# Will this change to a Trainium2 kernel pass its check?

The kernel runs 3 model parts in a row (vitl, musicgen, llama1b) on the 8 cores of one Trainium2 chip. It is written with Tile and Bass and kept as a source tree under src/, which a build step joins into one file. The check builds it, runs it in the instruction-level simulator with the race detector on, and compares the outputs with a reference. The source before the change passes.

## The change

~~~diff
--- a/src/common/consts.py
+++ b/src/common/consts.py
@@ -33,8 +33,10 @@
     for name in ("picks", "pick16", "odd", "own"):
         t = v.memset(c[name][:], 0.0)
     t.then_inc(s.dve, 1)
-    v.wait_ge(s.dve, n.dve + 2)
-    v.wait_ge(s.gp, n.gp + 2)
+    return n._replace(gp=n.gp + 3, dve=n.dve + 2)
+def build_picks(k, n):
+    nc, c, s = k.nc, k.sb, k.s
+    v = nc.vector
     with nc.allow_low_precision("sums of one 1 and zeros"):
         for i in range(NT):
             v.reduce_sum(c["picks"][:, i, J * i : J * i + J], c["ident"][:].rearrange("p (r j) -> p j r", j=J), axis=AX.X)
@@ -43,5 +45,5 @@
         src = c["ident"][:, 64 * h : 64 * h + 32].rearrange("p (i j o) -> p i j o", i=2, o=2)[:, :, :, 1]
         t = v.tensor_copy(c["odd"][:, h, :16].rearrange("p (i j) -> p i j", j=8), src)
     t.then_inc(s.dve, 1)
-    return n._replace(gp=n.gp + 3, dve=n.dve + 3)
+    return n._replace(dve=n.dve + 1)
 
--- a/src/common/mlp.py
+++ b/src/common/mlp.py
@@ -5,7 +5,7 @@
 DOWN = (7, 1, 2, 3, 4, 5)
 def up(k, n, w, first, parts, piece, leave):
     nc, sb, s = k.nc, k.sb, k.s
-    warm.idle(k, 14)
+    warm.idle(k, 8)
     nc.tensor.wait_ge(s.dve, n.dve)
     for a in range(2):
         slot = (piece + a) % AG_SLOTS
@@ -26,17 +26,24 @@
     nc, sb, s = k.nc, k.sb, k.s
     for load in range(first, first + parts):
         nc.tensor.wait_ge(s.load[load % RING], 16 * (load // RING + 1))
-    nc.tensor.wait_ge(*hidden)
     if tell:
         nc.gpsimd.wait_ge(s.pe, n.pe)
         exchange.tell(k, s.ag_free, release=[sb[f"ag{piece_in % AG_SLOTS}"][:], sb[f"ag{(piece_in + 1) % AG_SLOTS}"][:]])
         n = n._replace(tx=n.tx + 1)
+    def product(i, h, m):
+        return nc.tensor.matmul(k.ps[:, DOWN[2 * i + h], :], lhsT=sb["hid"][:, m, 128 * i : 128 * i + 128], rhs=sb[w][:, m, HALF * h : HALF * h + HALF], start=m == 0, stop=m == 3)
+    for h in range(2):
+        for m in range(3):
+            if h == 0:
+                nc.tensor.wait_ge(*hidden(m))
+            product(0, h, m)
+    nc.tensor.wait_ge(*hidden(3))
     for i in range(NT):
         for h in range(2):
+            for m in range(3 if i == 0 else 0, 4):
+                t = product(i, h, m)
+            t.then_inc(s.pe, 1)
             bank = k.ps[:, DOWN[2 * i + h], :]
-            for m in range(4):
-                t = nc.tensor.matmul(bank, lhsT=sb["hid"][:, m, 128 * i : 128 * i + 128], rhs=sb[w][:, m, HALF * h : HALF * h + HALF], start=m == 0, stop=m == 3)
-            t.then_inc(s.pe, 1)
             engine, copy, sem = (nc.vector, nc.vector.tensor_copy, s.dve) if h == 0 else (nc.scalar, nc.scalar.copy, s.act)
             engine.wait_ge(s.pe, n.pe + 2 * i + h + 1)
             copy(sb["part"][:, i, HALF * h : HALF * h + HALF], bank).then_inc(sem, 1)
@@ -47,7 +54,7 @@
             nc.gpsimd.wait_ge(s.rs_free, 16 * ((piece + i) // RS_SLOTS))
         exchange.scatter(k, sb[f"rs{slot}"][:], sb["part"][:, i, :], s.rs[slot], "R (S j) c -> S (R j) c")
     nc.tensor.wait_ge(s.dve, n.dve + 1)
-    warm.idle(k, 12)
+    warm.idle(k, 6)
     return n._replace(pe=n.pe + 6, act=n.act + 3, dve=n.dve + 3, tx=n.tx + 3)
 def collect(k, n, piece, tell):
     nc, sb, s = k.nc, k.sb, k.s
--- a/src/common/norm_rows.py
+++ b/src/common/norm_rows.py
@@ -29,7 +29,7 @@
     nc.gpsimd.tensor_tensor(mv[low, 3:4], mv[low, 2:3], sb["neghalf"][low, :], ALU.pow).then_inc(s.gp, 1)
     for a in range(2):
         nc.tensor.matmul(k.ps[:, 1 + a, 0:256], lhsT=shift, rhs=sb["sel8"][:, 2 * a : 2 * a + 2, :, :].rearrange("q k n l -> q (k n l)"), start=True, stop=False)
-    warm.idle(k, 9)
+    warm.idle(k, 6)
     nc.tensor.wait_ge(s.dve, n.dve + 7)
     for a in range(2):
         for b in range(2):
--- a/src/common/qkv.py
+++ b/src/common/qkv.py
@@ -1,6 +1,6 @@
 from src.common.sems import RING
 from src.common.shapes import ACT, ALU, KT, T, natural
-def run(k, n, w, first, rhs, order, when, bias=None):
+def run(k, n, w, first, rhs, order, when, banks, bias=None):
     nc, sb, s = k.nc, k.sb, k.s
     for j, name in enumerate(w):
         nc.tensor.wait_ge(s.load[(first + j) % RING], 16 * ((first + j) // RING + 1))
@@ -8,7 +8,7 @@
             if j == 0:
                 for sem, value in when.get(kk, ()):
                     nc.tensor.wait_ge(sem, value)
-            src, acc = rhs(kk), k.ps[:, 4 + j, :T]
+            src, acc = rhs(kk), k.ps[:, banks[j], :T]
             if len(src.shape) > 2:
                 acc = natural(acc)
             t = nc.tensor.matmul(acc, lhsT=sb[name][:, kk, :], rhs=src, start=a == 0, stop=a == KT - 1)
@@ -23,10 +23,10 @@
     nc.scalar.wait_ge(s.pe, n.pe + 1)
     for h in range(2):
         H = slice(64 * h, 64 * h + 64)
-        leave("act", sb["q2"][H, h, :], k.ps[H, 4, :T], 0, H).then_inc(s.act, 1)
+        leave("act", sb["q2"][H, h, :], k.ps[H, banks[0], :T], 0, H).then_inc(s.act, 1)
     nc.vector.wait_ge(s.pe, n.pe + 2)
-    leave("dve", sb["kT"][:], k.ps[:, 5, :T], 1, slice(0, 128)).then_inc(s.dve, 1)
+    leave("dve", sb["kT"][:], k.ps[:, banks[1], :T], 1, slice(0, 128)).then_inc(s.dve, 1)
     nc.scalar.wait_ge(s.pe, n.pe + 3)
-    leave("act", sb["vT"][:], k.ps[:, 6, :T], 2, slice(0, 128)).then_inc(s.act, 1)
+    leave("act", sb["vT"][:], k.ps[:, banks[2], :T], 2, slice(0, 128)).then_inc(s.act, 1)
     return n._replace(pe=n.pe + 3, act=n.act + 3, dve=n.dve + 1)
 
--- a/src/llama1b/config.py
+++ b/src/llama1b/config.py
@@ -1,5 +1,5 @@
 EPS = 1e-6
-GATE, UP, DOWN = 28, 32, 36
+GATE, UP, DOWN = 36, 44, 52
 VEC = 4
 SLOTS, OUT = 128, 96
 CHUNKS = 4
--- a/src/llama1b/down.py
+++ b/src/llama1b/down.py
@@ -9,7 +9,7 @@
     slot = lambda c: sb[f"rs{cfg.REDUCE + c // 2}"][:, HALF * (c % 2) : HALF * (c % 2) + HALF]
     for c in range(cfg.CHUNKS):
         nc.tensor.matmul(k.ps[32 * c : 32 * c + 32, 0, :], lhsT=sb["odd"][:, c % 2, :], rhs=sb["y1"][:], start=True, stop=False)
-    for load in range(cfg.DOWN, cfg.DOWN + 4):
+    for load in range(cfg.DOWN, cfg.DOWN + 8):
         nc.tensor.wait_ge(s.load[load % RING], 16 * (load // RING + 1))
     nc.tensor.wait_ge(s.dve, n.dve)
     for c in range(cfg.CHUNKS):
--- a/src/llama1b/gate_up.py
+++ b/src/llama1b/gate_up.py
@@ -9,27 +9,25 @@
         engine.wait_ge(s.dve, n.dve)
         engine.tensor_tensor(sb[f"lh{half}"][:], sb["lhall"][:], g, ALU.mult).then_inc(sem, 1)
     slots = lambda t: t.rearrange("p r (i j) -> p i r j", i=2)
-    for m in range(8):
-        for up in range(2):
-            acc = k.ps[:, 3 + 2 * (m % 2) + up, 0:128]
-            if m == 0:
-                for load in range(cfg.UP if up else cfg.GATE, (cfg.UP if up else cfg.GATE) + 4):
+    acc = lambda up, m: k.ps[:, 3 + 2 * up + m % 2, 128 * (m // 2) : 128 * (m // 2) + 128]
+    for up, (w, first) in enumerate((("l_wgate", cfg.GATE), ("l_wup", cfg.UP))):
+        for m in range(8):
+            if m >= 2:
+                nc.tensor.wait_ge(*((s.dve, n.dve + m) if up else (s.act, n.act + m - 1)))
+            for kk in range(16):
+                if m == 0 and kk % 2 == 0:
+                    load = first + kk // 2
                     nc.tensor.wait_ge(s.load[load % RING], 16 * (load // RING + 1))
-            if m >= 2 and not up:
-                nc.tensor.wait_ge(s.dve, n.dve + m)
-            for kk in range(16):
                 if m == 0 and not up and kk % 8 == 0:
                     nc.tensor.wait_ge(*((s.gp, n.gp + 1) if kk else (s.dve, n.dve + 1)))
-                t = nc.tensor.matmul(acc.rearrange("p (i r j) -> p i r j", i=2, r=8), lhsT=sb["l_wup" if up else "l_wgate"][:, kk, 128 * m : 128 * m + 128],
+                t = nc.tensor.matmul(acc(up, m).rearrange("p (i r j) -> p i r j", i=2, r=8), lhsT=sb[w][:, kk, 128 * m : 128 * m + 128],
                                      rhs=slots(sb[f"lh{kk // 8}"][:, :, kk % 8, :]), start=kk == 0, stop=kk == 15)
             t.then_inc(s.pe, 1)
-        gate, up_acc = (k.ps[:, 3 + 2 * (m % 2) + up, 0:128] for up in range(2))
-        nc.scalar.wait_ge(s.pe, n.pe + 2 * m + 1)
-        if m >= 2:
-            nc.scalar.wait_ge(s.dve, n.dve + m)
-        nc.scalar.activation(sb["sl"][:, m % 2, :], gate, ACT.Silu).then_inc(s.act, 1)
-        nc.vector.wait_ge(s.pe, n.pe + 2 * m + 2)
+    for m in range(8):
+        nc.scalar.wait_ge(s.pe, n.pe + m + 1)
+        nc.scalar.activation(sb["sl"][:, m, :], acc(0, m), ACT.Silu).then_inc(s.act, 1)
+        nc.vector.wait_ge(s.pe, n.pe + 8 + m + 1)
         nc.vector.wait_ge(s.act, n.act + m + 1)
-        nc.vector.tensor_tensor(sb["hidT"][:, m, :], up_acc, sb["sl"][:, m % 2, :], ALU.mult).then_inc(s.dve, 1)
+        nc.vector.tensor_tensor(sb["hidT"][:, m, :], acc(1, m), sb["sl"][:, m, :], ALU.mult).then_inc(s.dve, 1)
     return n._replace(pe=n.pe + 16, act=n.act + 8, dve=n.dve + 9, gp=n.gp + 1)
 
--- a/src/llama1b/norm.py
+++ b/src/llama1b/norm.py
@@ -30,7 +30,7 @@
     v.tensor_copy(mv[up, 3:4], mv[low, 3:4]).then_inc(s.dve, 1)
     v.wait_ge(s.dve, n.dve + 6)
     v.tensor_scalar(sb["scale"][:, 0:32].rearrange("p (h t) -> p h t", h=2), sb["odd"][:, :, :16], mv[:, 3:4], None, ALU.mult).then_inc(s.dve, 1)
-    warm.idle(k, 10)
+    warm.idle(k, 6)
     nc.tensor.wait_ge(s.dve, n.dve + 7)
     for q in range(4):
         t = nc.tensor.matmul(k.ps[:, 1, 32 * q : 32 * q + 32], lhsT=y1[:, 128 * q : 128 * q + 128], rhs=sb["scale"][:, 0:32], start=True, stop=True)
--- a/src/llama1b/plan.py
+++ b/src/llama1b/plan.py
@@ -7,14 +7,14 @@
     "l_wgate": ([128, 16, 1024], BF, 0), "l_wup": ([128, 16, 1024], BF, 32 * KB), "l_wdn": ([128, 8, 2048], BF, 64 * KB)}
 FRONT, FRONT_END = arena.stack(plan.LAYERS, [
     ("lh", [128, KT, 16], BF), ("lhall", [128, CORES, KT, 16], BF), ("lh0", [128, CORES, KT, 16], BF), ("lh1", [128, CORES, KT, 16], BF),
-    ("sl", [128, 2, 128], BF), ("hidT", [128, 8, 128], BF), ("fin", [128, HALF], BF)])
+    ("sl", [128, 8, 128], BF), ("hidT", [128, 8, 128], BF), ("fin", [128, HALF], BF)])
 BACK, BACK_END = arena.stack(plan.TABLE["q2"][2], [("lpart", [128, 2048], BF), *((f"y2_{c}", [128, HALF], BF) for c in range(cfg.CHUNKS))])
 assert BACK_END <= plan.TABLE["rec"][2]
 GAIN, END = arena.stack(plan.LAYERS + 21 * KB, [("gv", [16, 128], BF), ("gcol", [128, 16], FP)])
 TABLE = WEIGHTS | FRONT | BACK | GAIN
 def loads(k):
     rows = ((cfg.GATE, "l_wgate", "gate"), (cfg.UP, "l_wup", "up"), (cfg.DOWN, "l_wdn", "down"))
-    return [x for at, name, c in rows for x in parts(at, k.sb[name][:], tiles(k.io["llama1b_w_" + c]), 4)]
+    return [x for at, name, c in rows for x in parts(at, k.sb[name][:], tiles(k.io["llama1b_w_" + c]), 8)]
 def vectors(k):
     return [(k.sb["gv"][:], k.io["llama1b_g_m"].rearrange("(k p) -> k p", p=128))]
 
--- a/src/musicgen/attention.py
+++ b/src/musicgen/attention.py
@@ -4,8 +4,8 @@
 from src.musicgen import config as cfg
 def run(k, n):
     s, sb = k.s, k.sb
-    warm.idle(k, 14)
-    n = qkv.run(k, n, ("m_wq", "m_wk", "m_wv"), cfg.WQ, lambda kk: tile(k, cfg.GATHER_IN, kk), PIECE_TILES[0] + PIECE_TILES[1], arrivals(k, cfg.GATHER_IN))
+    warm.idle(k, 8)
+    n = qkv.run(k, n, ("m_wq", "m_wk", "m_wv"), cfg.WQ, lambda kk: tile(k, cfg.GATHER_IN, kk), PIECE_TILES[0] + PIECE_TILES[1], arrivals(k, cfg.GATHER_IN), (4, 5, 6))
     n = attend.run(k, n, causal=True)
     k.nc.gpsimd.wait_ge(s.dve, n.dve)
     exchange.scatter(k, sb["mixall1"][:, :384].rearrange("p (r l) -> p r l", r=8), sb["mixT"][:], s.mix[1], "R p S t -> S p R t")
--- a/src/musicgen/config.py
+++ b/src/musicgen/config.py
@@ -1,7 +1,7 @@
 EPS = 1e-5
 MK = 6
-MEM, WCK, WCV = 8, 9, 10
-WQ, WO, WCQ, WCO, WUP, WDN = 15, 18, 20, 22, 24, 26
+MEM, WCK, WCV = 10, 11, 12
+WQ, WO, WCQ, WCO, WUP, WDN = 17, 20, 24, 28, 32, 34
 VEC = 3
 GATHER_IN, GATHER_MLP, REDUCE = 2, 4, 3
 
--- a/src/musicgen/cross.py
+++ b/src/musicgen/cross.py
@@ -7,7 +7,7 @@
     nc, sb, s = k.nc, k.sb, k.s
     nc.tensor.wait_ge(s.act, n.act - 1)
     nc.tensor.wait_ge(s.dve, n.dve - 1)
-    for load in (cfg.WCQ, cfg.WCQ + 1):
+    for load in range(cfg.WCQ, cfg.WCQ + 4):
         nc.tensor.wait_ge(s.load[load % RING], 16 * (load // RING + 1))
     for r in range(CORES):
         for a, kk in enumerate(ORDER):
--- a/src/musicgen/mlp.py
+++ b/src/musicgen/mlp.py
@@ -8,7 +8,7 @@
         nc.scalar.wait_ge(s.pe, n.pe + m + 1)
         nc.scalar.activation(sb["hid"][:, m, :], k.ps[:, 3 + m, :T], ACT.Gelu_apprx_tanh).then_inc(s.act, 1)
     n = mlp.up(k, n, "m_wup", cfg.WUP, 2, cfg.GATHER_MLP, leave)._replace(act=n.act + 4)
-    n = mlp.down(k, n, "m_wdn", cfg.WDN, 2, cfg.REDUCE, (s.act, n.act), piece_in=cfg.GATHER_MLP, tell=False)
+    n = mlp.down(k, n, "m_wdn", cfg.WDN, 2, cfg.REDUCE, lambda m: (s.act, n.act - 3 + m), piece_in=cfg.GATHER_MLP, tell=False)
     nc.scalar.preload_act_table(ACT.Silu)
     return n
 
--- a/src/musicgen/plan.py
+++ b/src/musicgen/plan.py
@@ -22,9 +22,9 @@
             Load(cfg.WCK, sb["m_wck"][:], tiles(io["musicgen_w_ck"])), Load(cfg.WCV, sb["m_wcv"][:], tiles(io["musicgen_w_cv"]))]
 def loads(k):
     sb, io = k.sb, k.io
-    two = lambda at, c: parts(at, sb["m_w" + c][:], tiles(io["musicgen_w_" + {"up": "up", "dn": "down"}.get(c, c)]), 2)
+    some = lambda at, c, count: parts(at, sb["m_w" + c][:], tiles(io["musicgen_w_" + {"dn": "down"}.get(c, c)]), count)
     out = [Load(cfg.WQ + j, sb["m_w" + c][:], tiles(io["musicgen_w_" + c])) for j, c in enumerate("qkv")]
-    return out + two(cfg.WO, "o") + two(cfg.WCQ, "cq") + two(cfg.WCO, "co") + two(cfg.WUP, "up") + two(cfg.WDN, "dn")
+    return out + some(cfg.WO, "o", 4) + some(cfg.WCQ, "cq", 4) + some(cfg.WCO, "co", 4) + some(cfg.WUP, "up", 2) + some(cfg.WDN, "dn", 2)
 def vectors(k):
     io, sb, out = k.io, k.sb, []
     for i, c in enumerate("acm"):
--- a/src/musicgen/project.py
+++ b/src/musicgen/project.py
@@ -4,7 +4,7 @@
     nc, s, sb = k.nc, k.s, k.sb
     rows.residual(k, ["y0"])
     nc.tensor.wait_ge(s.mix[1], 16)
-    n = rows.project(k, n, "mixall1", "m_wo", cfg.WO, 2)
+    n = rows.project(k, n, "mixall1", "m_wo", cfg.WO, 4)
     src = k.ps[:, rows.BANK, :]
     n = norm_rows.run(k, n, src, (s.pe, n.pe), cfg.EPS, sb["gain2"][:], sb["shift2"][:], sb["mine0"])
     nc.scalar.wait_ge(s.dve, n.dve - 3)
--- a/src/musicgen/project_cross.py
+++ b/src/musicgen/project_cross.py
@@ -5,7 +5,7 @@
     nc, s, sb = k.nc, k.s, k.sb
     rows.residual(k, ["hi", "lo"])
     nc.tensor.wait_ge(s.dve, n.dve)
-    n = rows.project(k, n, "cmix", "m_wco", cfg.WCO, 2)
+    n = rows.project(k, n, "cmix", "m_wco", cfg.WCO, 4)
     src = k.ps[:, rows.BANK, :]
     n = norm_rows.run(k, n, src, (s.pe, n.pe), cfg.EPS, sb["gain3"][:], sb["shift3"][:], sb["mine1"])
     n = send(k, n, "mine1", cfg.GATHER_MLP)
--- a/src/schedule.py
+++ b/src/schedule.py
@@ -17,28 +17,28 @@
     nc, s = k.nc, k.s
     with section(k, "vitl", s.done[0]):
         nc.scalar.preload_act_table_set(EXP_LN)
-        stream.issue(k, w[0:8])
+        stream.issue(k, w[0:10])
         stream.vectors(k, nc.scalar, v_cfg.VEC_IN, v_plan.vectors_in(k))
         n = consts.build(k, n)
         nc.scalar.wait_ge(s.dve, 2)
         stream.vectors(k, nc.scalar, v_cfg.VEC_OWN, own_rows(k))
         stream.vectors(k, nc.scalar, v_cfg.VEC_MID, v_plan.vectors_mid(k))
         nc.tensor.wait_ge(s.dve, 1)
-        warm.idle(k, 24)
+        warm.idle(k, 16)
         n = v_norm.run(k, n)
         nc.gpsimd.wait_ge(s.pe, n.pe)
         exchange.tell(k, s.entered, release=[k.sb["x"][:], k.sb["xn"][:]])
         n = n._replace(tx=1)
-        stream.issue(k, w[8:15], after=[(s.pe, n.pe)])
+        stream.issue(k, w[10:20], after=[(s.pe, n.pe)])
         n = v_attention.run(k, n)
         n = m_source.run(k, n)
-        warm.idle(k, 8)
-        stream.issue(k, w[15:19], after=[(s.mix[0], 16)])
+        warm.idle(k, 4)
+        stream.issue(k, w[20:22], after=[(s.mix[0], 16)])
         stream.vectors(k, nc.sync, m_cfg.VEC, m_plan.vectors(k))
         n = v_project.run(k, n)
-        stream.issue(k, w[19:21], after=[(s.ag[1], 16)])
+        stream.issue(k, w[22:25], after=[(s.ag[1], 16)])
         n = v_mlp.run(k, n)
-        stream.issue(k, w[21:22], after=[(s.rs[2], 16)])
+        stream.issue(k, w[25:26], after=[(s.rs[2], 16)])
         n = v_out.run(k, n)
         close(k, n)
     return n
@@ -46,20 +46,21 @@
     nc, s = k.nc, k.s
     with section(k, "musicgen", s.done[1], [(s.stored[0], "y0all")]):
         n = m_norm.run(k, n)
+        nc.gpsimd.wait_ge(s.ag[3], 16)
         n = outputs.send(k, n, "y0", "y0all", s.rows[0])
-        stream.issue(k, w[22:28], after=[(s.ag[3], 16)])
+        stream.issue(k, w[26:32], after=[(s.ag[3], 16)])
         n = m_attention.run(k, n)
-        warm.idle(k, 10)
+        warm.idle(k, 5)
         nc.gpsimd.wait_ge(s.rows[0], 96)
         nc.gpsimd.nop().then_inc(s.stored[0], 1)
-        stream.issue(k, w[28:33], after=[(s.mix[1], 16)])
+        stream.issue(k, w[32:44], after=[(s.mix[1], 16)])
         n = m_project.run(k, n)
         n = m_cross.queries(k, n)
         n = m_cross.run(k, n)
         n = m_project_cross.run(k, n)
-        stream.issue(k, w[33:35], after=[(s.ag[1], 32)])
+        stream.issue(k, w[44:48], after=[(s.ag[1], 32)])
         n = m_mlp.run(k, n)
-        stream.issue(k, w[35:36], after=[(s.rs[1], 32)])
+        stream.issue(k, w[48:49], after=[(s.rs[1], 32)])
         stream.vectors(k, nc.sync, l_cfg.VEC, l_plan.vectors(k))
         n = m_out.run(k, n)
         close(k, n)
@@ -70,9 +71,10 @@
     with section(k, "llama1b", s.done[2], [(s.stored[1], "y1all")] + [(s.stored[2 + c], f"y2_{c}") for c in chunks]):
         n = l_norm.run(k, n)
         n = l_norm.gain(k, n)
+        nc.gpsimd.wait_ge(s.lh, 16)
         n = outputs.send(k, n, "y1", "y1all", s.rows[1])
-        stream.issue(k, w[36:40], after=[(s.lh, 16)])
-        warm.idle(k, 12)
+        stream.issue(k, w[49:60], after=[(s.lh, 16)])
+        warm.idle(k, 6)
         n = l_gate_up.run(k, n)
         nc.gpsimd.wait_ge(s.rows[1], 96)
         nc.gpsimd.nop().then_inc(s.stored[1], 1)
--- a/src/vitl/attention.py
+++ b/src/vitl/attention.py
@@ -1,10 +1,12 @@
-from src.common import attend, exchange, qkv
+from src.common import attend, consts, exchange, qkv
 from src.common.shapes import ALU, KT
 from src.vitl import config as cfg
+from src.vitl.norm_in import LEAVE, count
 def run(k, n):
     s, sb = k.s, k.sb
-    when = {kk: [(s.act, n.act - 3 + kk // 2)] if kk % 2 == 0 else [(s.dve, n.dve - 3 + kk // 2)] for kk in range(KT)}
-    n = qkv.run(k, n, ("v_wq", "v_wk", "v_wv"), cfg.WQ, lambda kk: sb["hT"][:, kk, :], range(KT), when, bias=sb["vcol"][:, 16:19])
+    when = {kk: [(s.act, n.act - 3 + count(kk, 0)) if e == 0 else (s.dve, n.dve - 5 + count(kk, 1))] for kk, e in enumerate(LEAVE)}
+    n = qkv.run(k, n, ("v_wq", "v_wk", "v_wv"), cfg.WQ, lambda kk: sb["hT"][:, kk, :], range(KT), when, (0, 1, 2), bias=sb["vcol"][:, 16:19])
+    n = consts.build_picks(k, n)
     n = attend.run(k, n, causal=False)
     k.nc.gpsimd.wait_ge(s.dve, n.dve)
     k.nc.gpsimd.wait_ge(s.entered, 16)
--- a/src/vitl/config.py
+++ b/src/vitl/config.py
@@ -1,5 +1,5 @@
 EPS = 1e-5
-X, WQ, WO, WUP, WDN = 0, 3, 6, 11, 13
+X, WQ, WO, WUP, WDN = 0, 3, 6, 13, 15
 VEC_IN, VEC_OWN, VEC_MID = 0, 1, 2
 SIGMOID = 1.702
 
--- a/src/vitl/mlp.py
+++ b/src/vitl/mlp.py
@@ -14,7 +14,7 @@
         nc.vector.wait_ge(s.act, n.act + m + 1)
         nc.vector.scalar_tensor_tensor(hid[:, m, :], bank, vcol[:, 19 + m : 20 + m], sig[:, m % 2, :], ALU.add, ALU.mult).then_inc(s.dve, 1)
     n = mlp.up(k, n, "v_wup", cfg.WUP, 2, 0, leave)._replace(act=n.act + 4, dve=n.dve + 4)
-    n = mlp.down(k, n, "v_wdn", cfg.WDN, 2, 0, (s.dve, n.dve), piece_in=0, tell=True)
+    n = mlp.down(k, n, "v_wdn", cfg.WDN, 2, 0, lambda m: (s.dve, n.dve - 3 + m), piece_in=0, tell=True)
     nc.scalar.preload_act_table_set("natural_log_exp_and_others")
     return n
 
--- a/src/vitl/norm_in.py
+++ b/src/vitl/norm_in.py
@@ -1,44 +1,51 @@
-from src.common.shapes import ACT, ALU, KT, NT, narrow
+from src.common.shapes import ACT, ALU, D, KT, NT
 from src.vitl import config as cfg
-NORMED = (8, 12, 13)
-def turned(k, kk):
-    bank, at = kk % 2 + 2 * (kk // 4), 384 * (kk // 2 % 2)
-    return narrow(k, bank)[:, at : at + 384]
+LEAVE = (0, 1, 1, 0, 1, 1, 0, 1)
+def count(k, engine):
+    return sum(e == engine for e in LEAVE[: k + 1])
 def run(k, n):
     nc, sb, s = k.nc, k.sb, k.s
     x, xn, st, mv, vcol = (sb[c] for c in ("x", "xn", "st_in", "mv_in", "vcol"))
     ident = sb["ident"]
-    def norm(i):
-        nc.vector.wait_ge(s.gp, n.gp + i + 1)
-        nc.vector.tensor_scalar(xn[:, i, :], x[:, i, :], mv[:, i, 0:1], mv[:, i, 3:4], ALU.subtract, ALU.mult).then_inc(s.dve, 1)
-    for i in range(NT):
-        nc.vector.wait_ge(s.load[cfg.X + i], 16)
-        nc.vector.bn_stats(st[:, i, 0:6], x[:, i, 0:512])
-        nc.vector.bn_stats(st[:, i, 6:12], x[:, i, 512:1024]).then_inc(s.dve, 1)
-        nc.vector.wait_ge(s.dve, n.dve + 4 * i + 1)
-        nc.vector.bn_aggr(mv[:, i, 0:2], st[:, i, :]).then_inc(s.dve, 1)
-        nc.vector.wait_ge(s.dve, n.dve + 4 * i + 2)
-        nc.vector.tensor_scalar(mv[:, i, 2:3], mv[:, i, 1:2], cfg.EPS, None, ALU.add).then_inc(s.dve, 1)
-        nc.gpsimd.wait_ge(s.dve, n.dve + 4 * i + 3)
-        nc.gpsimd.tensor_tensor(mv[:, i, 3:4], mv[:, i, 2:3], sb["neghalf"][:], ALU.pow).then_inc(s.gp, 1)
-        if i == 0:
-            nc.vector.wait_ge(s.pe, n.pe + 1)
-            nc.vector.tensor_copy(vcol[:, 0:23], narrow(k, 4)[:, 0:23]).then_inc(s.dve, 1)
-        else:
-            norm(i - 1)
-    norm(NT - 1)
+    v, a, g = nc.vector, nc.scalar, nc.gpsimd
+    a.wait_ge(s.load[cfg.X + 2], 16)
+    a.activation(xn[:, 2, :], x[:, 2, :], ACT.Identity, scale=-1.0 / D, accum_out=mv[:, 2, 0:1]).then_inc(s.act, 1)
+    a.wait_ge(s.act, n.act + 1)
+    a.activation(xn[:, 2, :], x[:, 2, :], ACT.Square, bias=mv[:, 2, 0:1], accum_out=mv[:, 2, 1:2]).then_inc(s.act, 1)
+    g.wait_ge(s.act, n.act + 2)
+    g.tensor_scalar(mv[:, 2, 2:3], mv[:, 2, 1:2], 1.0 / D, cfg.EPS, ALU.mult, ALU.add).then_inc(s.gp, 1)
+    g.wait_ge(s.gp, n.gp + 1)
+    g.tensor_tensor(mv[:, 2, 3:4], mv[:, 2, 2:3], sb["neghalf"][:], ALU.pow).then_inc(s.gp, 1)
+    for i in range(2):
+        v.wait_ge(s.load[cfg.X + i], 16)
+        v.bn_stats(st[:, i, 0:6], x[:, i, 0:512])
+        v.bn_stats(st[:, i, 6:12], x[:, i, 512:1024]).then_inc(s.dve, 1)
+        v.wait_ge(s.dve, n.dve + 2 * i + 1)
+        v.bn_aggr(mv[:, i, 0:2], st[:, i, :]).then_inc(s.dve, 1)
+        g.wait_ge(s.dve, n.dve + 2 * i + 2)
+        g.tensor_scalar(mv[:, i, 2:3], mv[:, i, 1:2], cfg.EPS, None, ALU.add).then_inc(s.gp, 1)
+        g.wait_ge(s.gp, n.gp + 2 * i + 3)
+        g.tensor_tensor(mv[:, i, 3:4], mv[:, i, 2:3], sb["neghalf"][:], ALU.pow).then_inc(s.gp, 1)
+    for at, i, op in ((2, 2, ALU.add), (4, 0, ALU.subtract), (6, 1, ALU.subtract)):
+        v.wait_ge(s.gp, n.gp + at)
+        v.tensor_scalar(xn[:, i, :], x[:, i, :], mv[:, i, 0:1], mv[:, i, 3:4], op, ALU.mult).then_inc(s.dve, 1)
+    v.wait_ge(s.pe, n.pe + 1)
+    v.tensor_copy(vcol[:, 0:23], k.ps[:, 7, 384:407]).then_inc(s.dve, 1)
     nc.tensor.wait_ge(s.gp, n.gp - 1)
     nc.tensor.wait_ge(s.vec[cfg.VEC_IN], 16 * 6)
-    nc.tensor.transpose(narrow(k, 4)[:, 0:23], sb["vp"][:], ident[:23, :23]).then_inc(s.pe, 1)
-    for i in range(NT):
-        nc.tensor.wait_ge(s.dve, n.dve + NORMED[i])
+    nc.tensor.matmul(k.ps[:, 7, 384:407], lhsT=sb["vp"][:], rhs=ident[:23, :23], start=True, stop=True).then_inc(s.pe, 1)
+    for a_, i in enumerate((2, 0, 1)):
+        nc.tensor.wait_ge(s.dve, n.dve + 5 + a_ + (i == 1))
         for kk in range(KT):
-            t = nc.tensor.transpose(turned(k, kk)[:, 128 * i : 128 * i + 128], xn[:, i, 128 * kk : 128 * kk + 128], ident[:])
+            t = nc.tensor.matmul(k.ps[:, kk, 128 * i : 128 * i + 128], lhsT=xn[:, i, 128 * kk : 128 * kk + 128], rhs=ident[:], start=True, stop=True)
         t.then_inc(s.pe, 1)
-    nc.scalar.wait_ge(s.pe, n.pe + 4)
-    nc.vector.wait_ge(s.pe, n.pe + 4)
-    for kk in range(0, KT, 2):
-        nc.scalar.activation(sb["hT"][:, kk, :], turned(k, kk), ACT.Identity, bias=vcol[:, 8 + kk : 9 + kk], scale=vcol[:, kk : kk + 1]).then_inc(s.act, 1)
-        nc.vector.tensor_scalar(sb["hT"][:, kk + 1, :], turned(k, kk + 1), vcol[:, kk + 1 : kk + 2], vcol[:, 9 + kk : 10 + kk], ALU.mult, ALU.add).then_inc(s.dve, 1)
-    return n._replace(pe=n.pe + 4, act=n.act + 4, dve=n.dve + 17, gp=n.gp + 3)
+    a.wait_ge(s.pe, n.pe + 4)
+    v.wait_ge(s.pe, n.pe + 4)
+    for kk, engine in enumerate(LEAVE):
+        gain, bias, src = vcol[:, kk : kk + 1], vcol[:, 8 + kk : 9 + kk], k.ps[:, kk, 0:384]
+        if engine == 0:
+            a.activation(sb["hT"][:, kk, :], src, ACT.Identity, bias=bias, scale=gain).then_inc(s.act, 1)
+        else:
+            v.tensor_scalar(sb["hT"][:, kk, :], src, gain, bias, ALU.mult, ALU.add).then_inc(s.dve, 1)
+    return n._replace(pe=n.pe + 4, act=n.act + 5, dve=n.dve + 13, gp=n.gp + 6)
 
--- a/src/vitl/plan.py
+++ b/src/vitl/plan.py
@@ -19,7 +19,7 @@
     sb, io = k.sb, k.io
     out = [Load(cfg.X + i, sb["x"][:, i, :], io["vitl_x"][128 * i : 128 * i + 128, :]) for i in range(NT)]
     out += [Load(cfg.WQ + j, sb["v_w" + c][:], tiles(io["vitl_w_" + c])) for j, c in enumerate("qkv")]
-    return out + parts(cfg.WO, sb["v_wo"][:], tiles(io["vitl_w_o"]), 2)
+    return out + parts(cfg.WO, sb["v_wo"][:], tiles(io["vitl_w_o"]), 4)
 def loads_mlp(k):
     sb, io = k.sb, k.io
     return parts(cfg.WUP, sb["v_wup"][:], tiles(io["vitl_w_up"]), 2) + parts(cfg.WDN, sb["v_wdn"][:], tiles(io["vitl_w_down"]), 2)
--- a/src/vitl/project.py
+++ b/src/vitl/project.py
@@ -7,7 +7,7 @@
     nc.tensor.wait_ge(s.vec[cfg.VEC_MID], 16 * 5)
     rows.residual(k, ["own"], "v_bo")
     nc.tensor.wait_ge(s.mix[0], 16)
-    n = rows.project(k, n, "mixall0", "v_wo", cfg.WO, 2)
+    n = rows.project(k, n, "mixall0", "v_wo", cfg.WO, 4)
     src = k.ps[:, rows.BANK, :]
     n = norm_rows.run(k, n, src, (s.pe, n.pe), cfg.EPS, sb["gain0"][:], sb["shift0"][:], sb["mine0"])
     n = send(k, n, "mine0", 0)
~~~

## Review

The change alters load numbers, PSUM banks, semaphore counts and the order of the queues in many files. Which files make up src/, so that the modules that place memory, issue loads and set semaphores can be opened?

~~~text
$ wc -l src/*
    1 src/NAME
  206 src/build.py
   37 src/common/arena.py
   90 src/common/attend.py
   46 src/common/consts.py
   10 src/common/exchange.py
   19 src/common/gather.py
   63 src/common/mlp.py
   52 src/common/norm_rows.py
    9 src/common/outputs.py
   18 src/common/plan.py
   31 src/common/qkv.py
   20 src/common/rows.py
   18 src/common/section.py
   39 src/common/sems.py
   38 src/common/shapes.py
   24 src/common/stream.py
    5 src/common/warm.py
    6 src/llama1b/config.py
   35 src/llama1b/down.py
   34 src/llama1b/gate_up.py
   42 src/llama1b/norm.py
   19 src/llama1b/plan.py
   20 src/main.py
   12 src/musicgen/attention.py
    6 src/musicgen/config.py
   68 src/musicgen/cross.py
   13 src/musicgen/mlp.py
    8 src/musicgen/norm_in.py
    9 src/musicgen/out.py
   34 src/musicgen/plan.py
   11 src/musicgen/project.py
   13 src/musicgen/project_cross.py
   27 src/musicgen/source.py
   94 src/schedule.py
   13 src/vitl/attention.py
    4 src/vitl/config.py
   19 src/vitl/mlp.py
   43 src/vitl/norm_in.py
    8 src/vitl/out.py
   36 src/vitl/plan.py
   15 src/vitl/project.py
 1315 total
~~~

The listing named src/common/stream.py. On which engine queue does stream.issue place its loads, which waits stand ahead of each load, and which semaphore does it increment?

~~~text
$ cat -n src/common/stream.py | sed -n '1,24p'
1	from typing import Any, NamedTuple
2	from src.common.sems import RING
3	class Load(NamedTuple):
4	    n: int
5	    dst: Any
6	    src: Any
7	def check(loads):
8	    assert [x.n for x in loads] == list(range(len(loads)))
9	    return loads
10	def issue(k, loads, after=()):
11	    for sem, value in after:
12	        k.nc.sync.wait_ge(sem, value)
13	    for n, dst, src in loads:
14	        if n >= RING:
15	            k.nc.sync.wait_ge(k.s.load[n % RING], 16 * (n // RING))
16	        k.nc.sync.dma_start(out=dst, in_=src).then_inc(k.s.load[n % RING], 16)
17	def vectors(k, engine, batch, pairs):
18	    for dst, src in pairs:
19	        engine.dma_start(out=dst, in_=src).then_inc(k.s.vec[batch], 16)
20	def tiles(w):
21	    return w.rearrange("(k p) m -> p k m", p=128)
22	def parts(first, dst, src, count):
23	    step = dst.shape[1] // count
24	    return [Load(first + a, dst[:, step * a : step * a + step, :], src[:, step * a : step * a + step, :]) for a in range(count)]
~~~

stream.issue runs on nc.sync and load n waits for load n - RING, so loads 17 to 19 (m_wq, m_wk, m_wv) move ahead of the mix[0] wait. Hazards named: m_wq bytes against live vitl weights, PSUM banks 0 to 2 in qkv and attend, build_picks waits. Which banks and waits does attend use?

~~~text
$ cat -n src/common/attend.py | sed -n '1,80p'
1	from src.common.shapes import ACT, ALU, AX, NT, T, by_token, narrow, natural
2	KEYED = ((6, 0, 1), (2, 3, 4))
3	SCALE = 0.125
4	def run(k, n, causal):
5	    nc, sb, s = k.nc, k.sb, k.s
6	    q2, kT, p, v, top, topT = (sb[c] for c in ("q2", "kT", "p", "v", "top", "topT"))
7	    lo = lambda b: 128 * b if causal else 0
8	    def scores(h, i):
9	        w = 128 * (i + 1) if causal else T
10	        bank = k.ps[:, 3 * h + i, :]
11	        t = nc.tensor.matmul(bank[:, :w], lhsT=q2[:, h, 128 * i : 128 * i + 128], rhs=kT[:, :w], start=True, stop=not causal)
12	        if causal:
13	            t = nc.tensor.matmul(bank[:, 128 * i : w], lhsT=sb["ident"][:], rhs=sb["mask_qk"][:], start=False, stop=True)
14	        t.then_inc(s.pe, 1)
15	    def keyed(h, b):
16	        bank = k.ps[:, KEYED[h][b], :]
17	        nc.tensor.matmul(bank[:, lo(b) : T], lhsT=kT[:, 128 * b : 128 * b + 128], rhs=q2[:, h, lo(b) :], start=True, stop=False)
18	        if causal:
19	            nc.tensor.matmul(bank[:, lo(b) : lo(b) + 128], lhsT=sb["ident"][:], rhs=sb["mask_kq"][:], start=False, stop=False)
20	    def fold(h, b):
21	        bank = k.ps[:, KEYED[h][b], :]
22	        for i in range(lo(b) // 128, NT):
23	            t = nc.tensor.matmul(bank[:, 128 * i : 128 * i + 128], lhsT=sb["minus3"][:, i, :], rhs=topT[:, h, :], start=False, stop=i == NT - 1)
24	        t.then_inc(s.pe, 1)
25	    def turn_top(h):
26	        nc.tensor.transpose(narrow(k, 7)[0:3, 512 + 128 * h : 640 + 128 * h], top[:, h, 0:3], sb["ident"][:]).then_inc(s.pe, 1)
27	    def weigh(h):
28	        H = slice(64 * h, 64 * h + 64)
29	        for b in range(NT):
30	            nc.tensor.wait_ge(s.act, n.act + 2 + 3 * h + b)
31	            nc.tensor.matmul(k.ps[H, 5, lo(b) : T], lhsT=v[:, b, H], rhs=p[:, h, b, lo(b) :], start=b == 0, stop=b == NT - 1)
32	            t = nc.tensor.matmul(k.ps[H, 6, lo(b) : T], lhsT=sb["ones"][:], rhs=p[:, h, b, lo(b) :], start=b == 0, stop=b == NT - 1)
33	        return t
34	    nc.tensor.wait_ge(s.act, n.act - 1)
35	    nc.tensor.wait_ge(s.dve, n.dve)
36	    for h in range(2):
37	        for i in range(NT):
38	            scores(h, i)
39	    nc.tensor.wait_ge(s.act, n.act)
40	    for i in range(NT):
41	        t = nc.tensor.transpose(narrow(k, 7)[:, 128 * i : 128 * i + 128], sb["vT"][:, 128 * i : 128 * i + 128], sb["ident"][:])
42	    t.then_inc(s.pe, 1)
43	    for b in range(NT):
44	        if b:
45	            nc.tensor.wait_ge(s.dve, n.dve + b)
46	        keyed(0, b)
47	    nc.tensor.wait_ge(s.dve, n.dve + 3)
48	    nc.tensor.wait_ge(s.act, n.act + 1)
49	    turn_top(0)
50	    keyed(1, 0)
51	    nc.tensor.wait_ge(s.dve, n.dve + 5)
52	    for b in range(NT):
53	        fold(0, b)
54	    keyed(1, 1)
55	    nc.tensor.wait_ge(s.dve, n.dve + 6)
56	    keyed(1, 2)
57	    nc.tensor.wait_ge(s.dve, n.dve + 7)
58	    turn_top(1)
59	    nc.tensor.wait_ge(s.dve, n.dve + 8)
60	    for b in range(NT):
61	        fold(1, b)
62	    weigh(0)
63	    weigh(1).then_inc(s.pe, 1)
64	    def maxima(h, i):
65	        w = 128 * (i + 1) if causal else T
66	        nc.vector.wait_ge(s.pe, n.pe + 3 * h + i + 1)
67	        nc.vector.reduce_max(top[:, h, i : i + 1], k.ps[:, 3 * h + i, :w], axis=AX.X).then_inc(s.dve, 1)
68	    def topT_out(h):
69	        nc.vector.wait_ge(s.pe, n.pe + 8 + 4 * h)
70	        nc.vector.tensor_copy(topT[:, h, :], narrow(k, 7)[0:3, 512 + 128 * h : 640 + 128 * h]).then_inc(s.dve, 1)
71	    for i in range(NT):
72	        maxima(0, i)
73	    maxima(1, 0)
74	    topT_out(0)
75	    maxima(1, 1)
76	    maxima(1, 2)
77	    topT_out(1)
78	    nc.vector.wait_ge(s.act, n.act + 9)
79	    nc.vector.tensor_tensor(by_token(sb["mixT"][:]), natural(k.ps[:, 5, :T]), natural(sb["rec"][:]), ALU.mult).then_inc(s.dve, 1)
80	    nc.scalar.wait_ge(s.pe, n.pe + 7)
~~~

The stream lines showed no consumer wait ahead of a load beyond the after list, so placement decides. Which address does src/musicgen/plan.py give to m_wq, m_wk and m_wv?

~~~text
$ cat -n src/musicgen/plan.py | sed -n '1,34p'
1	from src.common import arena
2	from src.common.arena import BF, KB
3	from src.common.plan import LAYERS
4	from src.common.shapes import CORES, D, HALF, KT, NT, OWN
5	from src.common.stream import Load, parts, tiles
6	from src.musicgen import config as cfg
7	WEIGHTS = {
8	    "m_wck": ([128, cfg.MK, 128], BF, 38 * KB), "m_wcv": ([128, cfg.MK, 128], BF, 38 * KB + 1536),
9	    "m_wq": ([128, KT, 128], BF, 41 * KB), "m_wk": ([128, KT, 128], BF, 43 * KB), "m_wv": ([128, KT, 128], BF, 45 * KB),
10	    "m_wo": ([128, KT, D], BF, 47 * KB), "m_wcq": ([128, KT, D], BF, 63 * KB), "m_wco": ([128, KT, D], BF, 79 * KB),
11	    "m_wup": ([128, KT, 512], BF, 96 * KB), "m_wdn": ([128, 4, D], BF, 104 * KB),
12	}
13	OTHERS, END = arena.stack(LAYERS, [
14	    ("mem", [128, 128 * cfg.MK], BF), ("memT", [128, cfg.MK, 128], BF), ("kvmine", [128, 2, 128], BF),
15	    ("kv", [128, CORES, 2, 128], BF), ("cq", [128, CORES, 2, 64], BF), ("cp", [128, CORES, 2, OWN], BF),
16	    ("ctop", [128, CORES], BF), ("ctopT", [CORES, 2, 64], BF), ("crec", [128, CORES, OWN], arena.FP),
17	    ("cmix", [128, CORES * OWN + 16], BF), ("y1all", [128, NT, D], BF)])
18	TABLE = WEIGHTS | OTHERS
19	def loads_source(k):
20	    sb, io = k.sb, k.io
21	    return [Load(cfg.MEM, sb["mem"][:], io["musicgen_mem"]),
22	            Load(cfg.WCK, sb["m_wck"][:], tiles(io["musicgen_w_ck"])), Load(cfg.WCV, sb["m_wcv"][:], tiles(io["musicgen_w_cv"]))]
23	def loads(k):
24	    sb, io = k.sb, k.io
25	    two = lambda at, c: parts(at, sb["m_w" + c][:], tiles(io["musicgen_w_" + {"up": "up", "dn": "down"}.get(c, c)]), 2)
26	    out = [Load(cfg.WQ + j, sb["m_w" + c][:], tiles(io["musicgen_w_" + c])) for j, c in enumerate("qkv")]
27	    return out + two(cfg.WO, "o") + two(cfg.WCQ, "cq") + two(cfg.WCO, "co") + two(cfg.WUP, "up") + two(cfg.WDN, "dn")
28	def vectors(k):
29	    io, sb, out = k.io, k.sb, []
30	    for i, c in enumerate("acm"):
31	        gain = io["musicgen_g_" + c].rearrange("(n f) -> n f", n=2)
32	        out += [(sb[f"gain{i + 1}"][64 * h : 64 * h + 64, :], gain[h : h + 1, :].broadcast_to([64, HALF])) for h in range(2)]
33	        out.append((sb[f"shift{i + 1}"][:], io["musicgen_b_" + c].rearrange("(k p) -> k p", p=128)))
34	    return out
~~~

m_wq to m_wv lie at 41 to 47 KB, and m_wck starts at 38 KB. Which address does src/vitl/plan.py give to the vitl weights and v_wo?

~~~text
$ cat -n src/vitl/plan.py | sed -n '1,36p'
1	from src.common import arena
2	from src.common.arena import BF, FP, KB
3	from src.common.plan import LAYERS
4	from src.common.shapes import D, HALF, KT, NT, T
5	from src.common.stream import Load, parts, tiles
6	from src.vitl import config as cfg
7	WEIGHTS = {
8	    "v_wq": ([128, KT, 128], BF, 0), "v_wk": ([128, KT, 128], BF, 2 * KB), "v_wv": ([128, KT, 128], BF, 4 * KB),
9	    "v_wo": ([128, KT, D], BF, 6 * KB), "v_wup": ([128, KT, 512], BF, 22 * KB), "v_wdn": ([128, 4, D], BF, 30 * KB),
10	}
11	X_AT, XN_AT, HT_AT = LAYERS, LAYERS + 6 * KB, LAYERS + 12 * KB
12	OTHERS, END = arena.stack(LAYERS + 18 * KB, [
13	    ("own", [128, HALF], BF), ("vp", [23, 128], BF), ("vcol", [128, 24], FP), ("bup_s", [128, 4], FP),
14	    ("st_in", [128, NT, 12], FP), ("mv_in", [128, NT, 4], FP),
15	    ("v_bo", [2, HALF], BF), ("v_bdn", [2, HALF], BF)])
16	TABLE = WEIGHTS | OTHERS | {
17	    "x": ([128, NT, D], BF, X_AT), "xn": ([128, NT, D], BF, XN_AT), "hT": ([128, KT, T], BF, HT_AT)}
18	def loads_front(k):
19	    sb, io = k.sb, k.io
20	    out = [Load(cfg.X + i, sb["x"][:, i, :], io["vitl_x"][128 * i : 128 * i + 128, :]) for i in range(NT)]
21	    out += [Load(cfg.WQ + j, sb["v_w" + c][:], tiles(io["vitl_w_" + c])) for j, c in enumerate("qkv")]
22	    return out + parts(cfg.WO, sb["v_wo"][:], tiles(io["vitl_w_o"]), 2)
23	def loads_mlp(k):
24	    sb, io = k.sb, k.io
25	    return parts(cfg.WUP, sb["v_wup"][:], tiles(io["vitl_w_up"]), 2) + parts(cfg.WDN, sb["v_wdn"][:], tiles(io["vitl_w_down"]), 2)
26	def vectors_in(k):
27	    vp, io = k.sb["vp"], k.io
28	    row = lambda v: v.rearrange("(k p) -> k p", p=128)
29	    at = {"g_a": 0, "b_a": 8, "b_q": 16, "b_k": 17, "b_v": 18, "b_up": 19}
30	    return [(vp[r : r + io["vitl_" + c].shape[0] // 128, :], row(io["vitl_" + c])) for c, r in at.items()]
31	def vectors_mid(k):
32	    io, sb = k.io, k.sb
33	    gain = io["vitl_g_m"].rearrange("(n f) -> n f", n=2)
34	    out = [(sb["gain0"][64 * n : 64 * n + 64, :], gain[n : n + 1, :].broadcast_to([64, HALF])) for n in range(2)]
35	    out.append((sb["shift0"][:], io["vitl_b_m"].rearrange("(k p) -> k p", p=128)))
36	    return out + [(sb["v_" + c][:], io["vitl_b_" + d].rearrange("(n f) -> n f", n=2)) for c, d in (("bo", "o"), ("bdn", "down"))]
~~~

The placements answered: v_wdn from 30 KB holds 8 KB and m_wck starts at 38 KB, so m_wq to m_wv share no byte with vitl weights. The schedule showed consts.build ahead of the vitl norm, and the change splits it. Which increments of s.gp and s.dve does src/common/consts.py make, and which of them guarded the picks sums before?

~~~text
$ cat -n src/common/consts.py | sed -n '1,46p'
1	from src.common import arena
2	from src.common.arena import BF, FP
3	from src.common.shapes import ALU, AX, J, NT
4	NEG = -(2.0 ** 100)
5	TABLE, _END = arena.stack(arena.CONSTS, [
6	    ("ident", [128, 128], BF), ("mask_qk", [128, 128], BF), ("mask_kq", [128, 128], BF), ("ones", [128, 64], BF),
7	    ("picks", [128, NT, 64], BF), ("half2", [2, 2, 64], BF), ("sel8", [8, 4, 2, 64], BF), ("minus3", [3, 3, 128], BF),
8	    ("minus8", [8, 8, 128], BF), ("pick16", [128, 32], BF), ("odd", [128, 2, 32], BF), ("neghalf", [128, 1], FP), ("zeros", [128, 512], BF)])
9	assert _END <= arena.STATE
10	def diagonal(nc, t, pattern, value):
11	    nc.gpsimd.affine_select(t, t, pattern, ALU.not_equal, value, base=0, channel_multiplier=1)
12	def build(k, n):
13	    nc, c, s = k.nc, k.sb, k.s
14	    g = nc.gpsimd
15	    g.memset(c["ident"][:], 0.0)
16	    for name in ("half2", "minus3", "mask_qk", "mask_kq", "sel8", "minus8", "q2"):
17	        g.memset(c[name][:], 0.0)
18	    g.memset(c["neghalf"][:], -0.5).then_inc(s.gp, 1)
19	    g.wait_ge(s.gp, n.gp + 1)
20	    g.affine_select(c["ident"][:], c["ident"][:], [[-1, 128]], ALU.not_equal, 1.0, base=0, channel_multiplier=1).then_inc(s.gp, 1)
21	    diagonal(nc, c["minus3"][:], [[-1, 3], [0, 128]], -1.0)
22	    diagonal(nc, c["half2"][:], [[-1, 2], [0, 64]], 1.0)
23	    diagonal(nc, c["minus8"][:], [[-1, 8], [0, 128]], -1.0)
24	    diagonal(nc, c["sel8"][:], [[-1, 4], [-4, 2], [0, 64]], 1.0)
25	    for q, name in ((1, "mask_qk"), (-1, "mask_kq")):
26	        t = g.affine_select(c[name][:], c[name][:], [[-q, 128]], ALU.is_ge, NEG, base=0, channel_multiplier=q)
27	    t.then_inc(s.gp, 1)
28	    v = nc.vector
29	    v.memset(c["zeros"][:], 0.0).then_inc(s.dve, 1)
30	    v.memset(c["ones"][:], 1.0)
31	    for name in ("mixall0", "mixall1"):
32	        v.memset(c[name][:, 384:], 0.0)
33	    for name in ("picks", "pick16", "odd", "own"):
34	        t = v.memset(c[name][:], 0.0)
35	    t.then_inc(s.dve, 1)
36	    v.wait_ge(s.dve, n.dve + 2)
37	    v.wait_ge(s.gp, n.gp + 2)
38	    with nc.allow_low_precision("sums of one 1 and zeros"):
39	        for i in range(NT):
40	            v.reduce_sum(c["picks"][:, i, J * i : J * i + J], c["ident"][:].rearrange("p (r j) -> p j r", j=J), axis=AX.X)
41	        v.reduce_sum(c["pick16"][:, :16].rearrange("p (i j) -> p i j", j=8), c["ident"][:].rearrange("p (i r j) -> p i j r", i=2, j=8), axis=AX.X)
42	    for h in range(2):
43	        src = c["ident"][:, 64 * h : 64 * h + 32].rearrange("p (i j o) -> p i j o", i=2, o=2)[:, :, :, 1]
44	        t = v.tensor_copy(c["odd"][:, h, :16].rearrange("p (i j) -> p i j", j=8), src)
45	    t.then_inc(s.dve, 1)
46	    return n._replace(gp=n.gp + 3, dve=n.dve + 3)
~~~

attend lines 34 to 39 write banks 0 to 2 after act n.act-1, before the n.act wait. Which leave in qkv makes the last act count, and from which bank?

~~~text
$ cat -n src/common/qkv.py | sed -n '1,31p'
1	from src.common.sems import RING
2	from src.common.shapes import ACT, ALU, KT, T, natural
3	def run(k, n, w, first, rhs, order, when, bias=None):
4	    nc, sb, s = k.nc, k.sb, k.s
5	    for j, name in enumerate(w):
6	        nc.tensor.wait_ge(s.load[(first + j) % RING], 16 * ((first + j) // RING + 1))
7	        for a, kk in enumerate(order):
8	            if j == 0:
9	                for sem, value in when.get(kk, ()):
10	                    nc.tensor.wait_ge(sem, value)
11	            src, acc = rhs(kk), k.ps[:, 4 + j, :T]
12	            if len(src.shape) > 2:
13	                acc = natural(acc)
14	            t = nc.tensor.matmul(acc, lhsT=sb[name][:, kk, :], rhs=src, start=a == 0, stop=a == KT - 1)
15	        t.then_inc(s.pe, 1)
16	    def leave(engine, dst, src, j, rows):
17	        if bias is None:
18	            return nc.scalar.copy(dst, src) if engine == "act" else nc.vector.tensor_copy(dst, src)
19	        b = bias[rows, j : j + 1]
20	        if engine == "act":
21	            return nc.scalar.activation(dst, src, ACT.Identity, bias=b)
22	        return nc.vector.tensor_scalar(dst, src, b, None, ALU.add)
23	    nc.scalar.wait_ge(s.pe, n.pe + 1)
24	    for h in range(2):
25	        H = slice(64 * h, 64 * h + 64)
26	        leave("act", sb["q2"][H, h, :], k.ps[H, 4, :T], 0, H).then_inc(s.act, 1)
27	    nc.vector.wait_ge(s.pe, n.pe + 2)
28	    leave("dve", sb["kT"][:], k.ps[:, 5, :T], 1, slice(0, 128)).then_inc(s.dve, 1)
29	    nc.scalar.wait_ge(s.pe, n.pe + 3)
30	    leave("act", sb["vT"][:], k.ps[:, 6, :T], 2, slice(0, 128)).then_inc(s.act, 1)
31	    return n._replace(pe=n.pe + 3, act=n.act + 3, dve=n.dve + 1)
~~~

qkv lines 23 to 30 answered: the vT leave on the scalar engine makes the last of three act counts and reads the third bank, which the change sets to 2. attend line 10 gives bank 3h+i, so scores(0, 2) writes bank 2 columns 0 to 383, and the change puts the third qkv accumulator there. Where in docs/ is the race detector described, above all whether PSUM accesses of two engines count?

~~~text
$ grep -rnE '[Rr]ace.?[Dd]etect|detect_race|data race|happens.before|vector clock' docs
(library or docs, not printed)
~~~

The grep pointed to docs/trainium-docs/memories/02-psum.md lines 189 and 206: two engines' accesses to the same bank and the same quadrant, with no order between them, count even where their bytes differ. The changed norm_in also puts the vcol result and the kk 7 products in bank 7. Which pairs (write and read, engines, quadrants) does that page count?

~~~text
$ cat -n docs/trainium-docs/memories/02-psum.md | sed -n '170,225p'
(library or docs, not printed)
~~~

The PSUM page counts any two unordered accesses of two engines in one bank and quadrant. qkv, attend and norm_in touch k.ps, and the section lines decide what the end of a part releases. Does src/common/section.py put waits between the engines inside a part, which could order the scores products after the vT leave?

~~~text
$ cat -n src/common/section.py | sed -n '1,18p'
1	from contextlib import contextmanager
2	@contextmanager
3	def section(k, name, done, stored=()):
4	    nc = k.nc
5	    listed = {(sem, 1): [k.sb[t][:]] for sem, t in stored}
6	    k.sb.used.clear()
7	    with k.tc.tile_critical(name=name, done=listed):
8	        yield
9	        for engine in (nc.tensor, nc.vector, nc.scalar, nc.gpsimd, nc.sync):
10	            engine.nop().then_inc(done, 1)
11	        listed[(done, 5)] = [k.sb[t][:] for t in sorted(k.sb.used - {t for _, t in stored})] + [k.ps[:]]
12	def close(k, n):
13	    s, nc = k.s, k.nc
14	    nc.tensor.wait_ge(s.pe, n.pe)
15	    nc.scalar.wait_ge(s.act, n.act)
16	    nc.vector.wait_ge(s.dve, n.dve)
17	    nc.gpsimd.wait_ge(s.gp, n.gp)
18	    nc.gpsimd.wait_ge(s.sent, 16 * n.tx)
~~~

The section lines add waits in close, which the schedule calls at the end of a part, so none stands between qkv and attend. Which waits did src/vitl/norm_in.py hold around the vcol copy and the turned products before the change?

~~~text
$ cat -n src/vitl/norm_in.py | sed -n '1,43p'
1	from src.common.shapes import ACT, ALU, KT, NT, narrow
2	from src.vitl import config as cfg
3	NORMED = (8, 12, 13)
4	def turned(k, kk):
5	    bank, at = kk % 2 + 2 * (kk // 4), 384 * (kk // 2 % 2)
6	    return narrow(k, bank)[:, at : at + 384]
7	def run(k, n):
8	    nc, sb, s = k.nc, k.sb, k.s
9	    x, xn, st, mv, vcol = (sb[c] for c in ("x", "xn", "st_in", "mv_in", "vcol"))
10	    ident = sb["ident"]
11	    def norm(i):
12	        nc.vector.wait_ge(s.gp, n.gp + i + 1)
13	        nc.vector.tensor_scalar(xn[:, i, :], x[:, i, :], mv[:, i, 0:1], mv[:, i, 3:4], ALU.subtract, ALU.mult).then_inc(s.dve, 1)
14	    for i in range(NT):
15	        nc.vector.wait_ge(s.load[cfg.X + i], 16)
16	        nc.vector.bn_stats(st[:, i, 0:6], x[:, i, 0:512])
17	        nc.vector.bn_stats(st[:, i, 6:12], x[:, i, 512:1024]).then_inc(s.dve, 1)
18	        nc.vector.wait_ge(s.dve, n.dve + 4 * i + 1)
19	        nc.vector.bn_aggr(mv[:, i, 0:2], st[:, i, :]).then_inc(s.dve, 1)
20	        nc.vector.wait_ge(s.dve, n.dve + 4 * i + 2)
21	        nc.vector.tensor_scalar(mv[:, i, 2:3], mv[:, i, 1:2], cfg.EPS, None, ALU.add).then_inc(s.dve, 1)
22	        nc.gpsimd.wait_ge(s.dve, n.dve + 4 * i + 3)
23	        nc.gpsimd.tensor_tensor(mv[:, i, 3:4], mv[:, i, 2:3], sb["neghalf"][:], ALU.pow).then_inc(s.gp, 1)
24	        if i == 0:
25	            nc.vector.wait_ge(s.pe, n.pe + 1)
26	            nc.vector.tensor_copy(vcol[:, 0:23], narrow(k, 4)[:, 0:23]).then_inc(s.dve, 1)
27	        else:
28	            norm(i - 1)
29	    norm(NT - 1)
30	    nc.tensor.wait_ge(s.gp, n.gp - 1)
31	    nc.tensor.wait_ge(s.vec[cfg.VEC_IN], 16 * 6)
32	    nc.tensor.transpose(narrow(k, 4)[:, 0:23], sb["vp"][:], ident[:23, :23]).then_inc(s.pe, 1)
33	    for i in range(NT):
34	        nc.tensor.wait_ge(s.dve, n.dve + NORMED[i])
35	        for kk in range(KT):
36	            t = nc.tensor.transpose(turned(k, kk)[:, 128 * i : 128 * i + 128], xn[:, i, 128 * kk : 128 * kk + 128], ident[:])
37	        t.then_inc(s.pe, 1)
38	    nc.scalar.wait_ge(s.pe, n.pe + 4)
39	    nc.vector.wait_ge(s.pe, n.pe + 4)
40	    for kk in range(0, KT, 2):
41	        nc.scalar.activation(sb["hT"][:, kk, :], turned(k, kk), ACT.Identity, bias=vcol[:, 8 + kk : 9 + kk], scale=vcol[:, kk : kk + 1]).then_inc(s.act, 1)
42	        nc.vector.tensor_scalar(sb["hT"][:, kk + 1, :], turned(k, kk + 1), vcol[:, kk + 1 : kk + 2], vcol[:, 9 + kk : 10 + kk], ALU.mult, ALU.add).then_inc(s.dve, 1)
43	    return n._replace(pe=n.pe + 4, act=n.act + 4, dve=n.dve + 17, gp=n.gp + 3)
~~~

Old norm_in kept the vcol copy in bank 4 and the products in 0 to 3. Does any instruction in attend lines 81 to 90 hold the scores products until the vT leave is done?

~~~text
$ cat -n src/common/attend.py | sed -n '80,90p'
80	    nc.scalar.wait_ge(s.pe, n.pe + 7)
81	    nc.scalar.copy(v[:], narrow(k, 7)[:, 0:T].rearrange("p (i e) -> p i e", i=NT)).then_inc(s.act, 1)
82	    for h in range(2):
83	        for b in range(NT):
84	            nc.scalar.wait_ge(s.pe, n.pe + 9 + 4 * h + b)
85	            nc.scalar.activation(p[:, h, b, lo(b) :], k.ps[:, KEYED[h][b], lo(b) : T], ACT.Exp, scale=SCALE).then_inc(s.act, 1)
86	    nc.scalar.wait_ge(s.pe, n.pe + 16)
87	    nc.scalar.activation(sb["rec"][:], k.ps[:, 6, :T], ACT.Ln).then_inc(s.act, 1)
88	    nc.scalar.wait_ge(s.act, n.act + 8)
89	    nc.scalar.activation(sb["rec"][:], sb["rec"][:], ACT.Exp, scale=-1.0).then_inc(s.act, 1)
90	    return n._replace(pe=n.pe + 16, act=n.act + 9, dve=n.dve + 9)
~~~

attend lines 80 to 90 answered: nothing there holds the scores products. Does the check report the bank conflicts?

## Verdict

1. The change moves the vitl q, k and v accumulators from banks 4, 5, 6 to 0, 1, 2 (src/vitl/attention.py).
2. qkv.py lines 23 to 30: q2 leaves make act counts 1 and 2, and vT makes count 3, reading the third bank.
3. attend.py lines 34 to 39: PE waits act n.act-1 and dve n.dve, writes banks 0 to 5, and only then waits n.act. Before, vT lay in bank 6, first rewritten by keyed(0, 0) after that wait. Now scores(0, 2) writes bank 2 while the vT leave may read it; build_picks on DVE adds no act order. This weighs most.
4. New norm_in puts the vcol copy (dve 8) in bank 7. PE products for tiles 2 and 0 write bank 7 after dve 5 and 6, and the copy waits only for pe 1. The old copy used bank 4, apart from products in banks 0 to 3. The PSUM page counts unordered accesses by bank and quadrant.
5. m_wq to m_wv (41 to 47 KB) clear vitl weights, which end at 38 KB. The DVE wait on gp and dve counts in norm_in precedes build_picks.
6. Open: other cores' timing. Outcome: PE against ACT or DVE in one PSUM bank, a data race.

Forecast: data race.

## The check

~~~text
tile_stack_vitl_musicgen_llama1b.py: 40 modules, 1168 lines
E   concourse.bass_interp.WorkerRaceCondition: Worker process crashed during simulation: 1 (exit code 1), 2 (exit code 1), 3 (exit code 1), 4 (exit code 1), 5 (exit code 1), 6 (exit code 1), 7 (exit code 1), 8 (exit code 1)
E   Worker 1 raised bass_rust.PsumBankConflict: PSUM bank conflict (core 0): PE WRITE(banks) and the earlier DVE READ(banks) both use PSUM bank 7, partitions 0-31, and nothing orders them: the earlier instruction is DVE instruction #18 and engine PE is only synchronized with DVE instructions through #15. Two engines may not access one 2048-byte PSUM bank within the same 32-partition quadrant at the same time, reads included and whether or not their bytes overlap (here partitions 0-127 on DVE and 0-127 on PE): the bank is one single-ported RAM per partition and the hardware does not arbitrate. On trn2 the NEFF runs to completion and NRT reports TRAINIUM_NC_ERROR_TYPE_PSUM_COLLISION (NRT_EXEC_COMPLETED_WITH_ERR, code 1004), a colliding read can return corrupted data and a colliding Activation or DVE write is mostly dropped; measured for every pairing of a PE write, an Activation read or write and a DVE read or write in one block, clean across quadrants and across banks. Order the two with a semaphore wait, or put them on different banks. (neuron-cc's scheduler fences such pairs, in a p
E   Prior Instruction I-327 : DVE TensorCopy wait:S[pe]>=1 out=[dt.float32@timed_kernel/vcol_156_set:[[24, 128], [1, 23]]] in=[dt.float32@banks_set+3968:[[4096, 128], [1, 23]]]  update:S[dve]++1 layer=timed_kernel
E   Current Instruction I-339 :  PE Matmult out=[dt.float32@banks_set+3840:[[4096, 128], [1, 128]]] in=[dt.bfloat16@timed_kernel/ident_94_set:[[128, 128], [1, 128]], dt.bfloat16@timed_kernel/xn_163_set+2944:[[3072, 128], [1, 128]]] start_tensor_calc=True stop_tensor_calc=True tile_size=(128, 128) tile_position=(0, 0)  update:S[pe]++1 layer=timed_kernel
E   Prior READ AP: PhysicalAccessPattern(ap=[[4096, 128], [1, 23]], offset=3968, dtype=dt.float32, dynamic_ap_info=None, memref='banks', memsetref='banks_set', shape_register=None, bass_ap=None)
E   Current WRITE AP: PhysicalAccessPattern(ap=[[4096, 128], [1, 128]], offset=3840, dtype=dt.float32, dynamic_ap_info=None, memref='banks', memsetref='banks_set', shape_register=None, bass_ap=None)
E   Prior Instruction Traceback:
E     File "test_sim_stack_vitl_musicgen_llama1b.py", line 1161, in test_tile_stack_vitl_musicgen_llama1b
E       _rtest()
E     File "test_sim_stack_vitl_musicgen_llama1b.py", line 867, in test_tile_stack_vitl_musicgen_llama1b
E       _ret = tile_stack_vitl_musicgen_llama1b_kernel(tc, ins, outs)
E     File "src/main.py:20, in tile_stack_vitl_musicgen_llama1b_kernel
E       schedule__run(common_shapes__Kit(tc, nc, common_sems__allocate(tc), sb, arena.psum, io), common_shapes__Counts(), outs)
E     File "src/schedule.py:90, in schedule__run
E       n = schedule__vitl(k, n, w)
E     File "src/schedule.py:28, in schedule__vitl
E       n = vitl_norm_in__run(k, n)
E     File "src/vitl/norm_in.py:33, in vitl_norm_in__run
E       v.tensor_copy(vcol[:, 0:23], k.ps[:, 7, 384:407]).then_inc(s.dve, 1)
E   Current Instruction Traceback:
E     File "test_sim_stack_vitl_musicgen_llama1b.py", line 1161, in test_tile_stack_vitl_musicgen_llama1b
E       _rtest()
E     File "test_sim_stack_vitl_musicgen_llama1b.py", line 867, in test_tile_stack_vitl_musicgen_llama1b
E       _ret = tile_stack_vitl_musicgen_llama1b_kernel(tc, ins, outs)
E     File "src/main.py:20, in tile_stack_vitl_musicgen_llama1b_kernel
E       schedule__run(common_shapes__Kit(tc, nc, common_sems__allocate(tc), sb, arena.psum, io), common_shapes__Counts(), outs)
E     File "src/schedule.py:90, in schedule__run
E       n = schedule__vitl(k, n, w)
E     File "src/schedule.py:28, in schedule__vitl
E       n = vitl_norm_in__run(k, n)
E     File "src/vitl/norm_in.py:40, in vitl_norm_in__run
E       t = nc.tensor.matmul(k.ps[:, kk, 128 * i : 128 * i + 128], lhsT=xn[:, i, 128 * kk : 128 * kk + 128], rhs=ident[:], start=True, stop=True)
E   (The other workers' errors are in this exception's `raised`, and on stderr.)
1 failed
~~~

## Finding the cause

The check answered yes: PE writes bank 7 (norm_in line 40) against the DVE vcol copy there (line 33), with PE synchronized only through DVE instruction 15 of 18. The vT leave's read of bank 2, against the scores products of attend lines 34 to 39, is not named in the printed text but lacks an order too. Do both cures together let the kernel pass?

The change moved the vcol result to bank 7, where the kk 7 products also land. The DVE copy at norm_in line 33 was the eighth DVE increment, while PE waits for the fifth and sixth before tiles 2 and 0. The offset 3840 is 7 x 512 + 256, so the named product is tile 2, ahead of any wait for the copy. Putting the copy ahead of the three normalisations makes it the fifth increment, and the waits become 6, 7 and 8. The same class of fault stands in attend: scores(0, 2) writes bank 2 after act n.act-1, while the vT leave that reads the third qkv bank makes n.act. Bank 6 is rewritten after the n.act wait, so v goes there.

~~~diff
--- a/src/vitl/attention.py
+++ b/src/vitl/attention.py
@@ -5,7 +5,7 @@
 def run(k, n):
     s, sb = k.s, k.sb
     when = {kk: [(s.act, n.act - 3 + count(kk, 0)) if e == 0 else (s.dve, n.dve - 5 + count(kk, 1))] for kk, e in enumerate(LEAVE)}
-    n = qkv.run(k, n, ("v_wq", "v_wk", "v_wv"), cfg.WQ, lambda kk: sb["hT"][:, kk, :], range(KT), when, (0, 1, 2), bias=sb["vcol"][:, 16:19])
+    n = qkv.run(k, n, ("v_wq", "v_wk", "v_wv"), cfg.WQ, lambda kk: sb["hT"][:, kk, :], range(KT), when, (0, 1, 6), bias=sb["vcol"][:, 16:19])
     n = consts.build_picks(k, n)
     n = attend.run(k, n, causal=False)
     k.nc.gpsimd.wait_ge(s.dve, n.dve)
--- a/src/vitl/norm_in.py
+++ b/src/vitl/norm_in.py
@@ -26,16 +26,16 @@
         g.tensor_scalar(mv[:, i, 2:3], mv[:, i, 1:2], cfg.EPS, None, ALU.add).then_inc(s.gp, 1)
         g.wait_ge(s.gp, n.gp + 2 * i + 3)
         g.tensor_tensor(mv[:, i, 3:4], mv[:, i, 2:3], sb["neghalf"][:], ALU.pow).then_inc(s.gp, 1)
+    v.wait_ge(s.pe, n.pe + 1)
+    v.tensor_copy(vcol[:, 0:23], k.ps[:, 7, 384:407]).then_inc(s.dve, 1)
     for at, i, op in ((2, 2, ALU.add), (4, 0, ALU.subtract), (6, 1, ALU.subtract)):
         v.wait_ge(s.gp, n.gp + at)
         v.tensor_scalar(xn[:, i, :], x[:, i, :], mv[:, i, 0:1], mv[:, i, 3:4], op, ALU.mult).then_inc(s.dve, 1)
-    v.wait_ge(s.pe, n.pe + 1)
-    v.tensor_copy(vcol[:, 0:23], k.ps[:, 7, 384:407]).then_inc(s.dve, 1)
     nc.tensor.wait_ge(s.gp, n.gp - 1)
     nc.tensor.wait_ge(s.vec[cfg.VEC_IN], 16 * 6)
     nc.tensor.matmul(k.ps[:, 7, 384:407], lhsT=sb["vp"][:], rhs=ident[:23, :23], start=True, stop=True).then_inc(s.pe, 1)
     for a_, i in enumerate((2, 0, 1)):
-        nc.tensor.wait_ge(s.dve, n.dve + 5 + a_ + (i == 1))
+        nc.tensor.wait_ge(s.dve, n.dve + 6 + a_)
         for kk in range(KT):
             t = nc.tensor.matmul(k.ps[:, kk, 128 * i : 128 * i + 128], lhsT=xn[:, i, 128 * kk : 128 * kk + 128], rhs=ident[:], start=True, stop=True)
         t.then_inc(s.pe, 1)
~~~

The bank 7 conflict should go, since each turned product then follows the vcol copy, and the vT leave should raise no conflict from bank 6. The kernel likely passes; what could still fail is a hazard left open, such as accum_out or an unread path in another part.

~~~text
tile_stack_vitl_musicgen_llama1b.py: 40 modules, 1168 lines
Relative error of output 0 in the simulator: 3.888e-03
Relative error of output 1 in the simulator: 6.328e-03
Relative error of output 2 in the simulator: 7.626e-03
1 passed
~~~

The fix was run again with one part left out at a time (lines of the changed kernel):
- src/vitl/attention.py:8: needed; without it: E   concourse.bass_interp.WorkerRaceCondition: Worker process crashed during simulation: 1 (exit code 1), 2 (exit code 1), 3 (exit code 1), 4 (exit code 1), 5 (exit code 1), 6 (exit code 1), 7 (exit c
- src/vitl/norm_in.py:29: needed; without it: E   concourse.bass_interp.DeadlockException: Deadlock detected!
- src/vitl/norm_in.py:32: needed; without it: E   concourse.bass_interp.WorkerRaceCondition: Worker process crashed during simulation: 1 (exit code 1), 2 (exit code 1), 3 (exit code 1), 4 (exit code 1), 5 (exit code 1), 6 (exit code 1), 7 (exit c
- src/vitl/norm_in.py:38: needed; without it: E   concourse.bass_interp.WorkerFailure: Worker process crashed during simulation: 1 (exit code 1), 2 (exit code 1), 3 (exit code 1), 4 (exit code 1), 5 (exit code 1), 6 (exit code 1), 7 (exit code 1)

## Why

In src/vitl/norm_in.py the change put the vcol result and the kk 7 products in PSUM bank 7. There the DVE copy of vcol made the function's eighth s.dve increment, but PE waited for the fifth before tile 2. The check raised PsumBankConflict there, although the columns differ (384 to 406 against 256 to 383). The passing version makes the copy the fifth increment and has PE wait for the sixth. Restoring banks (0, 1, 2) in src/vitl/attention.py alone gave a WorkerRaceCondition; its printed text stops before naming a bank, so blaming scores(0, 2) against the vT leave rests on the source lines. The products of xn failed in the copy's bank after a wait that left the copy out; after waits that included the tile's normalisation they held in other banks, and there once the waits included the copy too.

Read before the verdict: src/common/stream.py:1-24, src/common/attend.py:1-80, src/musicgen/plan.py:1-34, src/vitl/plan.py:1-36, src/common/consts.py:1-46, src/common/qkv.py:1-31, docs/trainium-docs/memories/02-psum.md:170-225, src/common/section.py:1-18, src/vitl/norm_in.py:1-43, src/common/attend.py:80-90.
